# Will this change to a Trainium2 kernel pass its check?

The kernel runs 3 model parts in a row (internvit, dcn, santa) on the 8 cores of one Trainium2 chip. It is written with Tile and Bass and kept as a source tree under src/, which a build step joins into one file. The check builds it, runs it in the instruction-level simulator with the race detector on, and compares the outputs with a reference. The source before the change passes.

## The change

~~~diff
--- a/src/internvit/front.py
+++ b/src/internvit/front.py
@@ -56,12 +56,12 @@
         6: [lambda: vectors(env, units.plain)],
         17: [lambda: env.exchange.scatter(sb["iv_mixr0"][:], sb["iv_mixT"][:, 0])],
         19: [lambda: proj.residual(env, 0, units.plain)],
-        21: [lambda: fold.gain(env)],
-        22: [lambda: proj.residual(env, 1, units.plain)],
-        23: folds,
-        25: [first.project, lambda: env.stream.enter("iv_attend0", depth=8, behind="proj0")],
-        28: [first.center],
-        30: [first.send],
+        22: [first.project, lambda: env.stream.enter("iv_attend0", depth=8, behind="proj0")],
+        23: [lambda: fold.gain(env)],
+        24: [first.center],
+        26: [first.send],
+        28: [lambda: proj.residual(env, 1, units.plain)],
+        29: folds,
     }
     for k in range(TICKS):
         units.tick(k)
--- a/src/internvit/plan.py
+++ b/src/internvit/plan.py
@@ -51,6 +51,6 @@
     out += halves("iv_part", [128, 8, 8, 64], BF16, down, ("dcn_first", "sa_norm"))
     out += halves("iv_recv", [128, 8, 512], BF16, ("iv_proj1", "dcn_deep2"), finish)
     out += halves("iv_yT", [128, 8, 64], BF16, finish, ("sa_norm", "sa_norm"))
-    out += halves("iv_rows", [64, 1024], BF16, ("sa_norm", "sa_norm"), ("sa_finish", "sa_finish"))
+    out += halves("iv_rows", [64, 1024], BF16, ("dcn_deep2", "sa_norm"), ("sa_finish", "sa_finish"))
     return out
 
--- a/src/schedule.py
+++ b/src/schedule.py
@@ -35,7 +35,7 @@
         weights = iv_weights.weights(ins) + dcn_weights.weights(ins) + sa_weights.weights(ins)
         bufs = consts.buffers(STAGES[0], STAGES[-1]) + vectors.buffers(STAGES[0], STAGES[-1])
         bufs += iv_plan.buffers() + dcn_plan.buffers() + sa_plan.buffers()
-        bufs += [landing.buffer("sa_norm", "sa_finish") for landing in LANDING.values()]
+        bufs += [landing.buffer("dcn_deep2" if n == "y0_0" else "sa_norm", "sa_finish") for n, landing in LANDING.items()]
         bufs += [b for w in weights for b in w.buffers()]
         env = Env(tc, ins, outs, Arena(pool, STAGES, bufs), Banks(psum))
         env.stream.add(iv_weights.first_loads(ins), weights)
@@ -51,12 +51,13 @@
         with env.exchange.open([sb[n][:] for n in ("dcn_xT", "dcn_hid1r", "dcn_x1r")], 3, "third"):
             second_perceptron(env)
             dcn_columns(env)
-        with env.exchange.open([sb["sa_hall"][:], sb["iv_recv1"][:]], 2, "fourth"):
+        with env.exchange.open([sb["sa_hall"][:], sb["iv_recv1"][:], sb["y0_0"][:]], 3, "fourth"):
             send_part(env, 1)
+            send_rows(env, "y0_0", "iv_rows0", [finish.turn_rows(env, 0, env.banks.ring(7))])
             columns, deep = dcn_tokens(env)
             sa_norm.apply(env, env.banks.ring(6, 7))
             env.exchange.gather(sb["sa_hall"][:], sb["sa_h"][:], "R p c t -> S p R c t")
-        with env.exchange.open([sb["sa_recv"][:]] + [sb[n][:] for n in LANDING], 5, "fifth"):
+        with env.exchange.open([sb[n][:] for n in ("sa_recv", "y0_1", "y1", "y2")], 4, "fifth"):
             santa(env, rows_of_y0_and_y1(env, columns, deep))
 def setup(env):
     env.tables.use(LN_EXP)
@@ -76,13 +77,13 @@
 def first_perceptron(env):
     ring, small = (0, 1, 2, 3, 4, 5), env.banks.ring(6, 7)
     second = front.Project(env, 1, small)
+    mlp.up(env, 0, ring, (0, 1))
     second.project()
-    mlp.up(env, 0, ring, (0,))
     env.stream.enter("iv_attend0", "iv_proj0", "iv_proj1", "iv_up0", depth=4, behind="proj1")
+    mlp.up(env, 0, ring, (2,))
     second.center()
-    mlp.up(env, 0, ring, (1,))
+    mlp.up(env, 0, ring, (3,))
     second.send()
-    mlp.up(env, 0, ring, (2, 3))
     mlp.down(env, 0, ring)
     send_part(env, 0)
 def second_perceptron(env):
@@ -112,17 +113,14 @@
     dcn_rest.join(env, columns, deep, sa_config.MINE)
     return columns, deep
 def rows_of_y0_and_y1(env, columns, deep):
-    turned = [finish.turn_rows(env, 0, env.banks.ring(6))]
     finish.total(env, 1, env.banks.ring(7))
     for others in sa_config.OTHERS:
         dcn_rest.join(env, columns, deep, others)
-    turned.append(finish.turn_rows(env, 1, env.banks.ring(7)))
-    return turned + dcn_output.turn_rows(env, env.banks.ring(3, 4))
-def send_rows(env, turned):
-    for name, rows, banks in (("y0_0", "iv_rows0", turned[:1]), ("y0_1", "iv_rows1", turned[1:2]), ("y1", "dcn_rows", turned[2:])):
-        for g, ps in enumerate(banks):
-            env.nc.scalar.copy(env.sb[rows][:, g * 1024 : (g + 1) * 1024], ps[:].rearrange("p c d -> p (c d)"))
-        send(env, name, rows)
+    return [finish.turn_rows(env, 1, env.banks.ring(7))] + dcn_output.turn_rows(env, env.banks.ring(3, 4))
+def send_rows(env, name, rows, turned):
+    for g, ps in enumerate(turned):
+        env.nc.scalar.copy(env.sb[rows][:, g * 1024 : (g + 1) * 1024], ps[:].rearrange("p c d -> p (c d)"))
+    send(env, name, rows)
 def send(env, name, rows):
     slots = [LANDING[name].slot(env.sb, rank) for rank in range(CORES)]
     env.exchange.send_to_zero(slots, env.sb[name][:], env.sb[rows][:])
@@ -132,14 +130,14 @@
     warm.keep(env, 5, 10, sb["sa_wup_0"][:, 0, 0:512])
     sa_mlp.up(env, ring, range(1))
     env.stream.enter("sa_norm", "sa_up", "sa_down", depth=4)
-    send_rows(env, turned)
+    send_rows(env, "y0_1", "iv_rows1", turned[:1])
+    send_rows(env, "y1", "dcn_rows", turned[1:])
     sa_mlp.up(env, ring, range(1, 8))
     sa_mlp.down(env, (0, 1, 2, 3, 4, 5))
     env.exchange.scatter(sb["sa_recv"][:], sb["sa_part"][:].rearrange("p s n t -> p s (n t)"))
-    store(env, [(LANDING["y0_0"], env.outs[0], CUTS[0]), (LANDING["y0_1"], env.outs[0], CUTS[1])])
+    store(env, [(LANDING["y0_0"], env.outs[0], CUTS[0]), (LANDING["y0_1"], env.outs[0], CUTS[1]), (LANDING["y1"], env.outs[1], CUTS[0])])
     warm.keep(env, 6, 14, sb["sa_wdown_0"][:, 0, 0:512])
     sa_finish.total(env, env.banks.ring(7))
-    store(env, [(LANDING["y1"], env.outs[1], CUTS[0])], "sa_total")
     sa_finish.rows(env, small)
     send(env, "y2", "sa_rows")
     store(env, [(LANDING["y2"], env.outs[2], [(0, 24, 0)])])
~~~

## Review

No result has been printed yet; the change moves the send of y0_0 into the fourth exchange and reorders projection work. In which order does src/schedule.py issue the exchanges, the sends and the stage entries before the change?

~~~text
$ cat -n src/schedule.py | sed -n '1,80p'
1	from contextlib import ExitStack
2	from src.common import consts, vectors, warm
3	from src.common.arena import Arena
4	from src.common.banks import Banks
5	from src.common.env import Env
6	from src.common.kinds import ENG, PSUM
7	from src.common.tables import LN_EXP
8	from src.common.outputs import Landing, store
9	from src.common.rank import CORES
10	from src.common.tokens import CUTS
11	from src.dcn import config as dcn_config
12	from src.dcn import first as dcn_first
13	from src.dcn import output as dcn_output
14	from src.dcn import plan as dcn_plan
15	from src.dcn import rest as dcn_rest
16	from src.dcn import weights as dcn_weights
17	from src.internvit import config as iv_config
18	from src.internvit import finish, front, mlp, qkv
19	from src.internvit import plan as iv_plan
20	from src.internvit import weights as iv_weights
21	from src.santa import config as sa_config
22	from src.santa import finish as sa_finish
23	from src.santa import mlp as sa_mlp
24	from src.santa import norm as sa_norm
25	from src.santa import plan as sa_plan
26	from src.santa import weights as sa_weights
27	STAGES = ["load", "iv_norm", "iv_attend0", "iv_proj0", "iv_proj1", "iv_up0", "iv_down0"]
28	STAGES += ["iv_up1", "iv_finish0", "iv_down1", "dcn_first", "dcn_deep2", "dcn_cross1", "dcn_deep3", "dcn_join"]
29	STAGES += ["sa_norm", "sa_up", "sa_down", "sa_finish"]
30	LANDING = {n: Landing(n, rows, width) for n, rows, width in (("y0_0", 64, 1024), ("y0_1", 64, 1024), ("y1", 64, 2048), ("y2", 24, 2048))}
31	def run(tc, ins, outs):
32	    with ExitStack() as stack:
33	        pool = stack.enter_context(tc.tile_pool(name="arena", bufs=1))
34	        psum = stack.enter_context(tc.tile_pool(name="banks", bufs=1, space=PSUM))
35	        weights = iv_weights.weights(ins) + dcn_weights.weights(ins) + sa_weights.weights(ins)
36	        bufs = consts.buffers(STAGES[0], STAGES[-1]) + vectors.buffers(STAGES[0], STAGES[-1])
37	        bufs += iv_plan.buffers() + dcn_plan.buffers() + sa_plan.buffers()
38	        bufs += [landing.buffer("sa_norm", "sa_finish") for landing in LANDING.values()]
39	        bufs += [b for w in weights for b in w.buffers()]
40	        env = Env(tc, ins, outs, Arena(pool, STAGES, bufs), Banks(psum))
41	        env.stream.add(iv_weights.first_loads(ins), weights)
42	        sb = env.sb
43	        stack.enter_context(tc.manual_schedule(engines={ENG.PE, ENG.Activation, ENG.DVE, ENG.Pool}))
44	        setup(env)
45	        with env.exchange.open([sb["iv_mixr0"][:], sb["iv_mixr1"][:], sb["iv_h2all0"][:]], 3, "first"):
46	            units = front.keys_and_values(env)
47	            folds = [lambda: dcn_first.fold(env, "dcn_wd1"), lambda: dcn_first.fold(env, "dcn_wc0"), lambda: dcn_first.bias_plus_one(env)]
48	            front.attention(env, units, folds)
49	        with env.exchange.open([sb["iv_h2all1"][:], sb["iv_recv0"][:]], 2, "second"):
50	            first_perceptron(env)
51	        with env.exchange.open([sb[n][:] for n in ("dcn_xT", "dcn_hid1r", "dcn_x1r")], 3, "third"):
52	            second_perceptron(env)
53	            dcn_columns(env)
54	        with env.exchange.open([sb["sa_hall"][:], sb["iv_recv1"][:]], 2, "fourth"):
55	            send_part(env, 1)
56	            columns, deep = dcn_tokens(env)
57	            sa_norm.apply(env, env.banks.ring(6, 7))
58	            env.exchange.gather(sb["sa_hall"][:], sb["sa_h"][:], "R p c t -> S p R c t")
59	        with env.exchange.open([sb["sa_recv"][:]] + [sb[n][:] for n in LANDING], 5, "fifth"):
60	            santa(env, rows_of_y0_and_y1(env, columns, deep))
61	def setup(env):
62	    env.tables.use(LN_EXP)
63	    env.stream.enter("load", depth=8)
64	    iv_weights.early_columns(env)
65	    qkv.prepare(env)
66	    for page, prefix, names in (
67	        (0, "internvit", iv_config.VECTORS),
68	        (0, "dcn", dcn_config.VECTORS),
69	        (1, "dcn", dcn_config.MORE_VECTORS),
70	        (1, "santa", sa_config.VECTORS),
71	    ):
72	        for v in names:
73	            env.vectors.load(page, f"{prefix}_{v}", env.ins[f"{prefix}_{v}"][:], env.nc.gpsimd)
74	    iv_weights.own_rows(env)
75	    env.stream.enter("iv_norm", depth=8)
76	def first_perceptron(env):
77	    ring, small = (0, 1, 2, 3, 4, 5), env.banks.ring(6, 7)
78	    second = front.Project(env, 1, small)
79	    second.project()
80	    mlp.up(env, 0, ring, (0,))
~~~

The second half of src/schedule.py, from line 81 on, is not yet printed in full. In which order do the perceptrons, the deep tokens, the row sends and the stores stand there?

~~~text
$ cat -n src/schedule.py | sed -n '81,145p'
81	    env.stream.enter("iv_attend0", "iv_proj0", "iv_proj1", "iv_up0", depth=4, behind="proj1")
82	    second.center()
83	    mlp.up(env, 0, ring, (1,))
84	    second.send()
85	    mlp.up(env, 0, ring, (2, 3))
86	    mlp.down(env, 0, ring)
87	    send_part(env, 0)
88	def second_perceptron(env):
89	    ring, small = (0, 1, 2, 3, 4, 5), env.banks.ring(6, 7)
90	    mlp.up(env, 1, ring)
91	    finish.total(env, 0, small)
92	    env.exchange.gather(env.sb["dcn_xT"][:], env.sb["iv_yT0"][:], "R p c t -> S p R c t")
93	    mlp.down(env, 1, ring)
94	def send_part(env, half):
95	    env.exchange.scatter(env.sb[f"iv_recv{half}"][:], env.sb[f"iv_part{half}"][:].rearrange("p s n t -> p s (n t)"))
96	def dcn_columns(env):
97	    ring = env.banks.ring(0, 1, 2, 3, 4, 5)
98	    sb = env.sb
99	    dcn_first.own_columns(env)
100	    dcn_first.deep(env, ring)
101	    env.exchange.scatter(sb["dcn_hid1r"][:], sb["dcn_hid1"][:])
102	    dcn_first.cross(env, ring)
103	    env.exchange.scatter(sb["dcn_x1r"][:], sb["dcn_x1"][:])
104	def dcn_tokens(env):
105	    ring, small = env.banks.ring(0, 1, 2, 3, 4, 5), env.banks.ring(6, 7)
106	    dcn_rest.deep2(env, ring)
107	    env.stream.enter("iv_down0", "iv_up1", "iv_finish0", "iv_down1", "dcn_first", "dcn_deep2", depth=8, behind="dcn_wd2")
108	    columns = dcn_rest.cross1(env, ring, small)
109	    env.stream.enter("dcn_cross1", depth=8, behind="dcn_wc1")
110	    deep = dcn_rest.deep3(env, ring)
111	    env.stream.enter("dcn_deep3", "dcn_join", depth=8, behind="dcn_wd3")
112	    dcn_rest.join(env, columns, deep, sa_config.MINE)
113	    return columns, deep
114	def rows_of_y0_and_y1(env, columns, deep):
115	    turned = [finish.turn_rows(env, 0, env.banks.ring(6))]
116	    finish.total(env, 1, env.banks.ring(7))
117	    for others in sa_config.OTHERS:
118	        dcn_rest.join(env, columns, deep, others)
119	    turned.append(finish.turn_rows(env, 1, env.banks.ring(7)))
120	    return turned + dcn_output.turn_rows(env, env.banks.ring(3, 4))
121	def send_rows(env, turned):
122	    for name, rows, banks in (("y0_0", "iv_rows0", turned[:1]), ("y0_1", "iv_rows1", turned[1:2]), ("y1", "dcn_rows", turned[2:])):
123	        for g, ps in enumerate(banks):
124	            env.nc.scalar.copy(env.sb[rows][:, g * 1024 : (g + 1) * 1024], ps[:].rearrange("p c d -> p (c d)"))
125	        send(env, name, rows)
126	def send(env, name, rows):
127	    slots = [LANDING[name].slot(env.sb, rank) for rank in range(CORES)]
128	    env.exchange.send_to_zero(slots, env.sb[name][:], env.sb[rows][:])
129	def santa(env, turned):
130	    ring, small = (0, 1, 2, 5), env.banks.ring(6, 7)
131	    sb = env.sb
132	    warm.keep(env, 5, 10, sb["sa_wup_0"][:, 0, 0:512])
133	    sa_mlp.up(env, ring, range(1))
134	    env.stream.enter("sa_norm", "sa_up", "sa_down", depth=4)
135	    send_rows(env, turned)
136	    sa_mlp.up(env, ring, range(1, 8))
137	    sa_mlp.down(env, (0, 1, 2, 3, 4, 5))
138	    env.exchange.scatter(sb["sa_recv"][:], sb["sa_part"][:].rearrange("p s n t -> p s (n t)"))
139	    store(env, [(LANDING["y0_0"], env.outs[0], CUTS[0]), (LANDING["y0_1"], env.outs[0], CUTS[1])])
140	    warm.keep(env, 6, 14, sb["sa_wdown_0"][:, 0, 0:512])
141	    sa_finish.total(env, env.banks.ring(7))
142	    store(env, [(LANDING["y1"], env.outs[1], CUTS[0])], "sa_total")
143	    sa_finish.rows(env, small)
144	    send(env, "y2", "sa_rows")
145	    store(env, [(LANDING["y2"], env.outs[2], [(0, 24, 0)])])
~~~

src/schedule.py takes its Arena from src/common/arena.py, and the change widens the life of iv_rows0 and of the landing of y0_0. How does the arena place buffers by stage?

~~~text
$ cat -n src/common/arena.py | sed -n '1,61p'
1	import random
2	from src.common.kinds import size_of
3	ALIGN = 64
4	SMALL = 2048
5	PROLOGUE = 2
6	LIMIT = 207 * 1024
7	class Buf:
8	    def __init__(self, name, shape, dtype, first, last, need=None, early=None):
9	        self.name, self.shape, self.dtype, self.first, self.last = name, list(shape), dtype, first, last
10	        self.need, self.early = need, early
11	    def bytes(self):
12	        n = size_of(self.dtype)
13	        for d in self.shape[1:]:
14	            n *= d
15	        return -(-n // ALIGN) * ALIGN
16	class Plan:
17	    def __init__(self, bufs, stages, seed):
18	        self.at = {s: i for i, s in enumerate(stages)}
19	        self.stages = stages
20	        self.placed, self.offset, self.born = [], {}, {}
21	        fixed = [b for b in bufs if b.first is not None]
22	        random.Random(seed).shuffle(fixed)
23	        fixed.sort(key=lambda b: (self.at[b.last] < PROLOGUE, -b.bytes()))
24	        fits = all(self.put(b, self.at[b.first]) for b in fixed)
25	        born, self.lateness = 0, 0 if fits else float("inf")
26	        for b in bufs if fits else ():
27	            if b.first is None:
28	                tries = range(max(born, self.at[b.early]), self.at[b.need] + 1)
29	                born = next((s for s in tries if self.put(b, s)), len(stages))
30	                self.lateness += born * b.bytes() if born < len(stages) else float("inf")
31	    def put(self, b, born):
32	        last, n = self.at[b.last], b.bytes()
33	        assert born <= last, b.name
34	        busy = sorted((o, o + m) for o, m, lo, hi in self.placed if lo <= last and born <= hi)
35	        gaps, end = [], 0
36	        for o, e in busy + [(LIMIT, LIMIT)]:
37	            if o - end >= n:
38	                gaps.append((end, o))
39	            end = max(end, e)
40	        if not gaps:
41	            return False
42	        spot = gaps[-1][1] - n if n < SMALL and b.first is not None else gaps[0][0]
43	        self.placed.append((spot, n, born, last))
44	        self.offset[b.name], self.born[b.name] = spot, self.stages[born]
45	        return True
46	def best_plan(bufs, stages, tries=200):
47	    plan = min((Plan(bufs, stages, seed) for seed in range(tries)), key=lambda p: p.lateness)
48	    assert plan.lateness < float("inf"), "arena: no plan fits"
49	    return plan
50	class Arena:
51	    def __init__(self, pool, stages, bufs):
52	        self.pool = pool
53	        self.bufs = {b.name: b for b in bufs}
54	        assert len(self.bufs) == len(bufs), "two buffers of one name"
55	        self.plan = best_plan(bufs, stages)
56	        self.tiles = {}
57	    def __getitem__(self, name):
58	        if name not in self.tiles:
59	            b = self.bufs[name]
60	            self.tiles[name] = self.pool.tile(b.shape, b.dtype, name=name, tag=name, offset=self.plan.offset[name])
61	        return self.tiles[name]
~~~

The arena shares bytes purely by stage range. Open hazards: bytes of y0_0 and iv_rows0 from dcn_deep2 on, bank 7, and weights of mlp.up. In src/internvit/front.py the change moves first.project ahead of residual 1 and the folds. Which calls and which ring stand behind the moved steps?

~~~text
$ cat -n src/internvit/front.py | sed -n '1,71p'
1	from src.common import warm
2	from src.internvit import fold, norm_in, proj, qkv
3	from src.internvit.scores import TICKS, Attention
4	class Project:
5	    def __init__(self, env, half, ring):
6	        self.env, self.half, self.ring = env, half, ring
7	    def project(self):
8	        proj.project(self.env, self.half, self.ring)
9	        self.norm = proj.Norm(self.env, self.half, self.ring)
10	    def center(self):
11	        self.norm.center()
12	    def send(self):
13	        self.norm.scale()
14	        sb, half = self.env.sb, self.half
15	        self.env.exchange.gather(sb[f"iv_h2all{half}"][:], sb[f"iv_h2{half}"][:], "R p c t -> S p R c t")
16	        proj.keep(self.env, half)
17	def vectors(env, ring):
18	    for page in (0, 1):
19	        env.vectors.turn(page, ring)
20	    proj.scaled_biases(env)
21	    fold.bias(env, ring)
22	def keys_and_values(env):
23	    turns, mms = env.banks.ring(4, 5, 6, 7), env.banks.ring(2, 3)
24	    warm.keep(env, 0, 14, env.sb["iv_x1"][:, 0:512])
25	    units = Attention(env)
26	    units.plain = env.banks.ring(0, 1)
27	    norm_in.normalize(env, 0)
28	    pairs = norm_in.turn_rows(env, turns)
29	    norm_in.spread(env, 0, pairs)
30	    norm_in.normalize(env, 1)
31	    qkv.keys_queries(env, 0, mms)
32	    pairs = norm_in.turn_rows(env, turns)
33	    for i in (0, 1):
34	        units.row_maxima(0, i, 0)
35	    first = qkv.Values(env, 0, mms)
36	    first.multiply()
37	    first.store()
38	    norm_in.spread(env, 1, pairs)
39	    for i in (2, 3):
40	        units.row_maxima(0, i, 0)
41	    qkv.keys_queries(env, 1, mms)
42	    for i in range(4):
43	        units.row_maxima(1, i, 0)
44	    second = qkv.Values(env, 1, mms)
45	    for i in range(4):
46	        units.row_maxima(0, i, 1)
47	        second.multiply((i,))
48	    units.plain = env.banks.ring(0, 1, 2, 3)
49	    units.begin()
50	    second.store()
51	    return units
52	def attention(env, units, folds):
53	    sb = env.sb
54	    first = Project(env, 0, units.plain)
55	    steps = {
56	        6: [lambda: vectors(env, units.plain)],
57	        17: [lambda: env.exchange.scatter(sb["iv_mixr0"][:], sb["iv_mixT"][:, 0])],
58	        19: [lambda: proj.residual(env, 0, units.plain)],
59	        21: [lambda: fold.gain(env)],
60	        22: [lambda: proj.residual(env, 1, units.plain)],
61	        23: folds,
62	        25: [first.project, lambda: env.stream.enter("iv_attend0", depth=8, behind="proj0")],
63	        28: [first.center],
64	        30: [first.send],
65	    }
66	    for k in range(TICKS):
67	        units.tick(k)
68	        for step in steps.get(k, []):
69	            step()
70	    units.finish()
71	    env.exchange.scatter(sb["iv_mixr1"][:], sb["iv_mixT"][:, 1])
~~~

The attention steps call proj.residual, proj.project and proj.Norm, whose bodies have not been printed. Which tiles do these functions read and write, on which engines, and what does the project step need from the residuals?

~~~text
$ cat -n src/internvit/proj.py | sed -n '1,40p'
1	from src.common.kinds import BF16, repeat
2	from src.common.matmul import accumulate
3	from src.common.norms import ColumnNorm
4	from src.common.tokens import OWN
5	from src.common.transpose import turn
6	from src.internvit.config import CHUNKS, EPS
7	def scaled_biases(env):
8	    nc, sb, vec = env.nc, env.sb, env.vectors
9	    nc.vector.tensor_mul(sb["iv_lsb_a"][:], vec.cols("internvit_ls_a"), vec.cols("internvit_b_o"))
10	    nc.vector.tensor_mul(sb["iv_lsb_m"][:], vec.cols("internvit_ls_m"), vec.cols("internvit_b_down"))
11	def residual(env, half, ring):
12	    nc, sb = env.nc, env.sb
13	    ps = ring.next([128, CHUNKS, OWN], BF16)
14	    for c in range(CHUNKS):
15	        turn(env, ps[:, c, :], sb["iv_own"][:, half, c * 128 : (c + 1) * 128])
16	    nc.vector.tensor_add(sb[f"iv_xb{half}"][:], ps[:], repeat(sb["iv_lsb_a"][:], 2, OWN))
17	    nc.vector.tensor_add(sb[f"iv_xbb{half}"][:], sb[f"iv_xb{half}"][:], repeat(sb["iv_lsb_m"][:], 2, OWN))
18	def project(env, half, ring):
19	    nc, sb, vec = env.nc, env.sb, env.vectors
20	    ps = ring.next([128, CHUNKS, OWN])
21	    for m in range(CHUNKS):
22	        first = accumulate(nc, ps[:, m, :], [(env.stream.chunk("iv_wo", r)[:, m * 128 : (m + 1) * 128], sb[f"iv_mixr{half}"][:, r, :]) for r in range(8)])
23	        if m == 0:
24	            env.order.mark(f"proj{half}", first)
25	    tmp = sb[f"iv_tmp{half}"]
26	    nc.vector.tensor_mul(tmp[:], ps[:], vec.spread("internvit_ls_a", OWN))
27	    nc.vector.tensor_add(sb[f"iv_x1{half}"][:], tmp[:], sb[f"iv_xb{half}"][:])
28	def keep(env, half):
29	    sb = env.sb
30	    env.nc.vector.tensor_add(sb[f"iv_x1b{half}"][:], sb[f"iv_tmp{half}"][:], sb[f"iv_xbb{half}"][:])
31	class Norm:
32	    def __init__(self, env, half, ring):
33	        x1, c, sq, inv, self.h2 = (env.sb[f"iv_{n}{half}"][:] for n in ("x1", "c", "sq", "inv_m", "h2"))
34	        self.columns = ColumnNorm(env, x1, ring.next([128, 2, OWN]), inv, c, sq, EPS)
35	    def center(self):
36	        self.columns.mean()
37	        self.columns.squares()
38	    def scale(self):
39	        self.columns.variance()
40	        self.columns.scale(self.h2)
~~~

The change edits the iv_rows line of src/internvit/plan.py, of whose other lines only the few around it in the diff have been printed. Which first and last stages do the internvit buffers have, in particular those that the moved steps read?

~~~text
$ cat -n src/internvit/plan.py | sed -n '1,55p'
1	from src.common.arena import Buf
2	from src.common.kinds import BF16, F32
3	def halves(name, shape, dtype, first, last):
4	    return [Buf(f"{name}{b}", shape, dtype, first[b], last[b]) for b in (0, 1)]
5	def buffers():
6	    out = [
7	        Buf("iv_h", [128, 4, 1024], BF16, "iv_norm", "iv_norm"),
8	        Buf("iv_stats", [128, 8, 2, 6], F32, "iv_norm", "iv_norm"),
9	        Buf("iv_mv", [128, 8, 2], F32, "iv_norm", "iv_norm"),
10	        Buf("iv_rstd", [128, 8, 2], F32, "iv_norm", "iv_norm"),
11	        Buf("iv_hT", [128, 8, 1024], BF16, "iv_norm", "iv_norm"),
12	        Buf("iv_wq", [128, 8, 128], BF16, "load", "iv_norm"),
13	        Buf("iv_wk", [128, 8, 128], BF16, "load", "iv_norm"),
14	        Buf("iv_wv", [128, 8, 128], BF16, "load", "iv_norm"),
15	        Buf("iv_bv", [128, 128], BF16, "load", "iv_norm"),
16	        Buf("iv_early_raw", [128, 18], BF16, "load", "iv_norm"),
17	        Buf("iv_early", [128, 18], F32, "load", "iv_norm"),
18	        Buf("iv_v", [128, 8, 256], BF16, "load", "iv_proj0"),
19	        Buf("iv_mixT", [128, 2, 8, 64], BF16, "iv_attend0", "iv_down0"),
20	        Buf("iv_own", [64, 2, 1024], BF16, "load", "iv_proj0"),
21	        Buf("iv_lsb_a", [128, 8], F32, "load", "iv_proj1"),
22	        Buf("iv_lsb_m", [128, 8], F32, "load", "iv_proj1"),
23	        Buf("iv_bm", [128, 8], BF16, "iv_norm", "iv_norm"),
24	        Buf("iv_bup", [128, 4], F32, "iv_norm", "iv_up1"),
25	    ]
26	    out += [Buf("iv_inv", [128, 2, 512], F32, "iv_attend0", "iv_proj0")]
27	    out += [Buf(f"iv_pt{i}", [128, 512], BF16, "iv_attend0", "iv_proj0") for i in range(4)]
28	    out += [Buf(f"iv_tops{u}", [128, 4, 2], F32, "load", "iv_proj0") for u in range(4)]
29	    out += [Buf(f"iv_x{t}", [128, 1024], BF16, "load", "iv_norm") for t in range(8)]
30	    for h in (0, 1):
31	        out += [
32	            Buf(f"iv_q{h}", [128, 1024], BF16, "load", "iv_proj0"),
33	            Buf(f"iv_k{h}", [128, 1024], BF16, "load", "iv_proj0"),
34	            Buf(f"iv_max{h}", [128, 4, 65], BF16, "load", "iv_proj0"),
35	        ]
36	    proj, up, down, finish = (("iv_proj0", "iv_proj1"), ("iv_up0", "iv_up1"), ("iv_down0", "iv_down1"), ("iv_finish0", "sa_norm"))
37	    normed = ("iv_proj0", "iv_down0")
38	    out += halves("iv_mixr", [128, 8, 64], BF16, ("load", "load"), proj)
39	    out += halves("iv_xb", [128, 8, 64], F32, ("iv_attend0", "iv_attend0"), normed)
40	    out += halves("iv_xbb", [128, 8, 64], F32, ("iv_attend0", "iv_attend0"), normed)
41	    out += halves("iv_x1", [128, 8, 64], BF16, proj, normed)
42	    out += halves("iv_x1b", [128, 8, 64], F32, proj, finish)
43	    out += halves("iv_c", [128, 8, 64], BF16, proj, normed)
44	    out += halves("iv_sq", [128, 8, 64], BF16, proj, normed)
45	    out += halves("iv_tmp", [128, 8, 64], F32, proj, finish)
46	    out += halves("iv_inv_m", [128, 2, 64], F32, proj, normed)
47	    out += halves("iv_h2", [128, 8, 64], BF16, proj, down)
48	    out += halves("iv_h2all", [128, 8, 8, 64], BF16, ("load", "iv_proj1"), up)
49	    for m in range(4):
50	        out += [Buf(f"iv_hid{b}_{m}", [128, 512], BF16, up[b], down[b]) for b in (0, 1)]
51	    out += halves("iv_part", [128, 8, 8, 64], BF16, down, ("dcn_first", "sa_norm"))
52	    out += halves("iv_recv", [128, 8, 512], BF16, ("iv_proj1", "dcn_deep2"), finish)
53	    out += halves("iv_yT", [128, 8, 64], BF16, finish, ("sa_norm", "sa_norm"))
54	    out += halves("iv_rows", [64, 1024], BF16, ("sa_norm", "sa_norm"), ("sa_finish", "sa_finish"))
55	    return out
~~~

The change reorders mlp.up pieces around the stage entry of iv_up0 in first_perceptron, and the weight tables are still unseen. By which stage is each internvit weight needed, and at which does it end?

~~~text
$ cat -n src/internvit/weights.py | sed -n '1,27p'
1	from src.common.kinds import ds, repeat
2	from src.common.stream import Weight
3	from src.common.tokens import CUTS
4	def first_loads(ins):
5	    x = [(f"iv_x{t}", ins["internvit_x"][t * 128 : (t + 1) * 128, :]) for t in range(8)]
6	    w = [(f"iv_w{n}", ins[f"internvit_w_{n}"][:, :].rearrange("(p c) n -> p c n", c=8)) for n in "kqv"]
7	    return x[:4] + w + x[4:]
8	def weights(ins):
9	    return [
10	        Weight("iv_wo", ins["internvit_w_o"], "iv_proj0", "iv_proj1"),
11	        Weight("iv_wup", ins["internvit_w_up"], "iv_up0", "iv_up1", per=2),
12	        Weight("iv_wdown", ins["internvit_w_down"], "iv_down0", "iv_down1"),
13	    ]
14	def early_columns(env):
15	    nc, ins, raw = env.nc, env.ins, env.sb["iv_early_raw"]
16	    for i, n in enumerate(("g_a", "b_a")):
17	        nc.scalar.dma_start(out=raw[:, 8 * i : 8 * i + 8], in_=ins[f"internvit_{n}"][:].rearrange("(p c) -> p c", c=8))
18	    for i, n in enumerate(("b_k", "b_q")):
19	        nc.scalar.dma_start(out=raw[:, 16 + i : 17 + i], in_=ins[f"internvit_{n}"][:].unsqueeze(1))
20	    nc.scalar.dma_start(out=env.sb["iv_bv"][:], in_=repeat(ins["internvit_b_v"][:], 0, 128))
21	    nc.vector.tensor_copy(env.sb["iv_early"][:], raw[:])
22	def own_rows(env):
23	    me = env.rank.on(env.nc.gpsimd)
24	    x = env.ins["internvit_x"]
25	    for b in (0, 1):
26	        for first, n, row in CUTS[b]:
27	            env.nc.gpsimd.dma_start(out=env.sb["iv_own"][first : first + n, b, :], in_=x[ds(me * n + row, n), :])
~~~

iv_wup is needed by iv_up0. Norm takes one ring tile at project that center and scale use later, so ring turns between ticks 22 and 26 matter. Which ring tiles do the ticks take?

~~~text
$ cat -n src/internvit/scores.py | sed -n '1,79p'
1	from src.common import softmax
2	from src.common.tokens import CUTS, pick
3	from src.internvit.config import SCALE
4	UNITS = [(0, 0), (0, 1), (1, 0), (1, 1)]
5	TICKS = 8 * len(UNITS)
6	MAXIMA = {i: (1, i, 1) for i in range(4)}
7	MAXIMA.update({4 + i: (2, i // 2, i % 2) for i in range(8)})
8	MAXIMA.update({12 + i: (3, i // 2, i % 2) for i in range(8)})
9	LEAST = {4: 1, 12: 2, 20: 3}
10	SHIFT = {5: 1, 13: 2, 21: 3}
11	DIVIDE = {9: 0, 17: 1, 25: 2}
12	class Attention:
13	    def __init__(self, env):
14	        self.env, self.nc, self.sb = env, env.nc, env.sb
15	        self.plain, self.shifted, self.mixed = env.banks.ring(0, 1, 2, 3), env.banks.ring(4, 5), env.banks.ring(6, 7)
16	        self.scores, self.acc, self.rows = {}, {}, {}
17	    def row_maxima(self, u, i, b):
18	        half, h = UNITS[u]
19	        q, k, t = self.sb[f"iv_q{h}"], self.sb[f"iv_k{h}"], 4 * half + i
20	        ps = self.plain.next([128, 512])
21	        self.nc.tensor.matmul(ps[:], q[:, t * 128 : (t + 1) * 128], k[:, b * 512 : (b + 1) * 512], start=True, stop=True)
22	        softmax.row_max(self.nc, self.sb[f"iv_tops{u}"][:, i, b : b + 1], ps[:])
23	    def least(self, u):
24	        softmax.minus_max(self.nc, self.sb[f"iv_max{UNITS[u][1]}"][:, :, 64:65], self.sb[f"iv_tops{u}"][:])
25	    def turn_maxima(self, u):
26	        ps = self.rows[u] = self.plain.next([65, 4, 128])
27	        for i in range(4):
28	            self.nc.tensor.matmul(ps[:, i, :], self.sb[f"iv_max{UNITS[u][1]}"][:, i, :], self.env.consts.identity[:], start=True, stop=True)
29	    def shift(self, u):
30	        half, h = UNITS[u]
31	        ps = self.rows.pop(u)
32	        self.nc.scalar.copy(self.sb[f"iv_q{h}"][64:65, half * 512 : (half + 1) * 512], ps[64:65].rearrange("p i n -> p (i n)"))
33	    def shifted_scores(self, tick):
34	        u, t = divmod(tick, 8)
35	        half, h = UNITS[u]
36	        ps = self.scores[tick] = self.shifted.next([128, 512])
37	        lhsT, rhs = self.sb[f"iv_k{h}"][:, t * 128 : (t + 1) * 128], self.sb[f"iv_q{h}"][:, half * 512 : (half + 1) * 512]
38	        self.nc.tensor.matmul(ps[:], lhsT, rhs, start=True, stop=True)
39	    def weights(self, tick):
40	        softmax.weights(self.env, self.sb[f"iv_pt{tick % 4}"][:], self.scores.pop(tick)[:], SCALE)
41	    def gather_values(self, tick):
42	        u, t = divmod(tick, 8)
43	        h = UNITS[u][1]
44	        if t == 0:
45	            self.acc[u] = self.mixed.next([128, 512])
46	        lhsT = self.sb["iv_v"][:, t, 128 * h : 128 * h + 128]
47	        self.nc.tensor.matmul(self.acc[u][:], lhsT, self.sb[f"iv_pt{tick % 4}"][:], start=t == 0, stop=t == 7)
48	    def divide(self, u):
49	        half, h = UNITS[u]
50	        acc, inv = self.acc.pop(u), self.sb["iv_inv"]
51	        mine, sums = slice(64 * h, 64 * h + 64), slice(64 - 64 * h, 128 - 64 * h)
52	        softmax.inverse(self.env, inv[mine, 0, :], acc[sums, :], inv[mine, 1, :])
53	        for first, n, row in CUTS[half]:
54	            out = self.sb["iv_mixT"][mine, half, :, first : first + n]
55	            self.nc.vector.tensor_mul(out, pick(acc[mine, :], half, first, n, row), pick(inv[mine, 0, :], half, first, n, row))
56	    def begin(self):
57	        self.least(0)
58	        self.turn_maxima(0)
59	        self.shift(0)
60	        self.shifted_scores(0)
61	    def tick(self, k):
62	        self.weights(k)
63	        if k in SHIFT:
64	            self.shift(SHIFT[k])
65	        if k in DIVIDE:
66	            self.divide(DIVIDE[k])
67	        if k + 1 < TICKS:
68	            self.shifted_scores(k + 1)
69	        if k in LEAST:
70	            self.least(LEAST[k])
71	        if k in MAXIMA:
72	            self.row_maxima(*MAXIMA[k])
73	        if k:
74	            self.gather_values(k - 1)
75	        if k in LEAST:
76	            self.turn_maxima(LEAST[k])
77	    def finish(self):
78	        self.gather_values(TICKS - 1)
79	        self.divide(3)
~~~

The ticks take no plain bank after tick 20. The ring is handed out by env.banks, and the change puts fold.gain between project and center and puts turn_rows on bank 7 in the fourth exchange. How does the ring map its tiles to banks and reuse them?

~~~text
$ cat -n src/common/banks.py | sed -n '1,22p'
1	from src.common.kinds import F32, size_of
2	BANK_BYTES = 2048
3	class Banks:
4	    def __init__(self, pool):
5	        self.pool = pool
6	        self.count = 0
7	    def take(self, bank, shape, dtype=F32):
8	        n = size_of(dtype)
9	        for d in shape[1:]:
10	            n *= d
11	        self.count += 1
12	        tag = f"bank{bank}x{-(-n // BANK_BYTES)}"
13	        return self.pool.tile(list(shape), dtype, name=f"{tag}_{self.count}", tag=tag, offset=bank * BANK_BYTES)
14	    def ring(self, *ids):
15	        return Ring(self, ids)
16	class Ring:
17	    def __init__(self, banks, ids):
18	        self.banks, self.ids, self.turn = banks, ids, 0
19	    def next(self, shape, dtype=F32):
20	        bank = self.ids[self.turn % len(self.ids)]
21	        self.turn += 1
22	        return self.banks.take(bank, shape, dtype)
~~~

The moved step fold.gain now runs at tick 23, after project and before center, and its body is unseen. Which weights and tiles does it read and write, and does it take a bank?

~~~text
$ cat -n src/internvit/fold.py | sed -n '1,13p'
1	from src.common.matmul import accumulate
2	from src.internvit.config import CHUNKS
3	def bias(env, ring):
4	    nc, sb, vec = env.nc, env.sb, env.vectors
5	    nc.vector.tensor_copy(sb["iv_bm"][:], vec.cols("internvit_b_m"))
6	    ps = ring.next([128, 4])
7	    for m in range(4):
8	        accumulate(nc, ps[:, m : m + 1], [(env.stream.chunk("iv_wup", c)[:, m * 128 : (m + 1) * 128], sb["iv_bm"][:, c : c + 1]) for c in range(CHUNKS)])
9	    nc.vector.tensor_add(sb["iv_bup"][:], ps[:], vec.cols("internvit_b_up"))
10	def gain(env):
11	    for c in range(CHUNKS):
12	        w = env.stream.chunk("iv_wup", c)
13	        env.nc.vector.tensor_scalar_mul(w, w, env.vectors.col("internvit_g_m", c))
~~~

fold.gain takes no bank, so Norm keeps its bank until send. The stages give a new hazard: iv_hid0 tiles are born at iv_up0 and iv_wo and iv_mixr1 end at iv_proj1, so they may share bytes, yet mlp.up for parts 0 and 1 now stands ahead of second.project. What does mlp.up write, and on which engines?

~~~text
$ cat -n src/internvit/mlp.py | sed -n '1,25p'
1	from src.common import evac
2	from src.common.pipeline import Group
3	from src.internvit.config import CHUNKS
4	ALL = slice(None)
5	def weights(env, name):
6	    return [env.sb[f"{name}_{i}"][:] for i in range(4)]
7	def up(env, half, banks, parts=range(4)):
8	    nc, sb = env.nc, env.sb
9	    h2, groups = sb[f"iv_h2all{half}"], []
10	    for m in parts:
11	        pairs = [(env.stream.chunk("iv_wup", c)[:, m * 128 : (m + 1) * 128], h2[:, :, c, :]) for c in range(CHUNKS)]
12	        out, bias = sb[f"iv_hid{half}_{m}"][:], sb["iv_bup"][:, m : m + 1]
13	        groups.append(Group([128, 512], [(ALL, pairs)], "act", lambda ps, out=out, bias=bias: evac.gelu(env, out, ps, bias), out))
14	    env.pipeline.run(f"iv_up{half}_{parts[0]}", groups, banks, weights(env, "iv_wup") + [h2[:]], [sb["iv_bup"][:]])
15	def down(env, half, banks):
16	    nc, sb = env.nc, env.sb
17	    part, groups = sb[f"iv_part{half}"], []
18	    hid = [sb[f"iv_hid{half}_{k}"][:] for k in range(4)]
19	    for n in range(CHUNKS):
20	        pairs = [(env.stream.chunk("iv_wdown", k)[:, n * 128 : (n + 1) * 128], hid[k]) for k in range(4)]
21	        engine, out = "act" if n % 2 else "dve", part[:, :, n, :]
22	        def empty(ps, engine=engine, out=out):
23	            return evac.copy(nc, engine, out, ps.rearrange("p (s t) -> p s t", t=64))
24	        groups.append(Group([128, 512], [(ALL, pairs)], engine, empty, part[:]))
25	    env.pipeline.run(f"iv_down{half}", groups, banks, weights(env, "iv_wdown") + hid)
~~~

mlp.up writes iv_hid0 tiles on the activation engine, and its parts run through the pipeline. How does src/common/pipeline.py order its matmuls and evacuations, and does it hold them in a critical section?

~~~text
$ cat -n src/common/pipeline.py | sed -n '1,31p'
1	class Group:
2	    def __init__(self, shape, parts, engine, evacuate, out):
3	        self.shape, self.parts, self.engine, self.evacuate, self.out = shape, parts, engine, evacuate, out
4	class Pipeline:
5	    def __init__(self, env):
6	        self.env = env
7	        self.made = env.tc.alloc_semaphore("groups_made")
8	        self.empty = {e: env.tc.alloc_semaphore(f"groups_emptied_{e}") for e in ("act", "dve")}
9	    def run(self, name, groups, banks, reads, act_reads=()):
10	        nc, made, empty, done = self.env.nc, self.made, self.empty, {}
11	        engines = {"act": nc.scalar, "dve": nc.vector}
12	        counts, last = {"act": 0, "dve": 0}, []
13	        tiles = [self.env.banks.take(b, groups[0].shape) for b in banks[: len(groups)]]
14	        with self.env.tc.tile_critical(name=name, done=done):
15	            for i, g in enumerate(groups):
16	                ps = tiles[i % len(tiles)]
17	                if i >= len(tiles):
18	                    nc.tensor.wait_ge(*last[i - len(tiles)])
19	                for n, (view, pairs) in enumerate(g.parts):
20	                    for j, (lhsT, rhs) in enumerate(pairs):
21	                        mm = nc.tensor.matmul(ps[view], lhsT, rhs, start=j == 0, stop=j == len(pairs) - 1)
22	                mm.then_inc(made, 1)
23	                engines[g.engine].wait_ge(made, i + 1)
24	                counts[g.engine] += 1
25	                g.evacuate(ps[:]).then_inc(empty[g.engine], 1)
26	                last.append((empty[g.engine], counts[g.engine]))
27	                done.setdefault(last[-1], []).append(g.out)
28	            done.setdefault((made, len(groups)), []).extend(reads)
29	            for i, t in enumerate(tiles):
30	                done[last[range(i, len(groups), len(tiles))[-1]]].append(t[:])
31	            done.get((empty["act"], counts["act"]), []).extend(act_reads)
~~~

mlp.up writes the iv_hid0 tiles inside a critical section. Tiles carry explicit offsets, and the order of taking a tile and last using the one below it decides the iv_hid0 hazard. The placement of iv_hid0_0 and iv_hid0_1 against iv_mixr1 is still open, because no offset was printed. Does the build order the changed kernel, or does it stop on a cycle of tile waits?

## Verdict

1. front.py: project moves to tick 22 and residual 1 to 28. scores.py lines 6-10 take no plain bank after tick 20, and fold.gain (fold.py 10-13) takes none, so Norm's bank survives. Half 1's residual is still ahead of second.project. Closed.
2. y0_0 and iv_rows0 now live from dcn_deep2 (schedule.py, plan.py), as iv_recv1 does; the arena keeps them apart from live buffers. The weights should likely still fit; that was not computed, so it is open.
3. Bank 7 is taken through tiles (banks.py 13), whose waits Tile adds.
4. The weightiest risk: mlp.up for parts 0 and 1 now precedes second.project. iv_hid0 is born at iv_up0; iv_mixr1 (plan.py 38) and iv_wo end at iv_proj1. The arena may therefore give them the same bytes, and each iv_hid0 tile and iv_mixr1 have 1024 bytes per partition, packed from the top (arena.py 42). Before, project read iv_mixr1 first. Now the first write of iv_hid0 waits for a later matmul, behind the same critical section on the tensor engine. Nothing guards this; the offsets were not seen, so it is open and weighed as likely to fire: a deadlock at build.

Forecast: deadlock.

## The check

~~~text
tile_stack_internvit_dcn_santa.py: 46 modules, 1288 lines
E   concourse.bass_interp.DeadlockException: Deadlock detected!
E   Tile dcn_wc1_14_1277 (needed by I-6190, InstRemoteWaitInc from src/common/stream.py:37) is waiting for a slot of tag 'dcn_wc1_14' (without tag= or offset=, a tile's tag is its name) of pool 'arena' (bufs=1); live tiles on the bytes of that tag's free slots: iv_wo_0_130, iv_wo_1_131.
E   Tile dcn_wd3_0_1279 (needed by I-6192, InstRemoteWaitInc from src/common/stream.py:37) is waiting for a slot of tag 'dcn_wd3_0' (without tag= or offset=, a tile's tag is its name) of pool 'arena' (bufs=1); live tiles on the bytes of that tag's free slots: iv_wo_6_136, iv_wo_7_137.
E   Tile dcn_wc1_15_1278 (needed by I-6191, InstRemoteWaitInc from src/common/stream.py:37) is waiting for a slot of tag 'dcn_wc1_15' (without tag= or offset=, a tile's tag is its name) of pool 'arena' (bufs=1); live tiles on the bytes of that tag's free slots: iv_wo_2_132, iv_wo_3_133.
E   Tile sa_wup_4_2358 (needed by I-6302, InstRemoteWaitInc from src/common/stream.py:37) is waiting for a slot of tag 'sa_wup_4' (without tag= or offset=, a tile's tag is its name) of pool 'arena' (bufs=1); live tiles on the bytes of that tag's free slots: dcn_wc0_0_150.
E   Tile dcn_wd3_3_2349 (needed by I-6293, InstRemoteWaitInc from src/common/stream.py:37) is waiting for a slot of tag 'dcn_wd3_3' (without tag= or offset=, a tile's tag is its name) of pool 'arena' (bufs=1); live tiles on the bytes of that tag's free slots: iv_wup_2_140, iv_wup_3_141.
E   Tile sa_wup_0_2354 (needed by I-6298, InstRemoteWaitInc from src/common/stream.py:37) is waiting for a slot of tag 'sa_wup_0' (without tag= or offset=, a tile's tag is its name) of pool 'arena' (bufs=1); live tiles on the bytes of that tag's free slots: dcn_wd1_0_146.
E   Tile sa_wup_5_2359 (needed by I-6303, InstRemoteWaitInc from src/common/stream.py:37) is waiting for a slot of tag 'sa_wup_5' (without tag= or offset=, a tile's tag is its name) of pool 'arena' (bufs=1); live tiles on the bytes of that tag's free slots: dcn_wc0_1_151.
E   Tile dcn_wd3_5_2351 (needed by I-6295, InstRemoteWaitInc from src/common/stream.py:37) is waiting for a slot of tag 'dcn_wd3_5' (without tag= or offset=, a tile's tag is its name) of pool 'arena' (bufs=1); live tiles on the bytes of that tag's free slots: iv_wdown_2_144, iv_wdown_3_145.
E   Tile dcn_wd3_4_2350 (needed by I-6294, InstRemoteWaitInc from src/common/stream.py:37) is waiting for a slot of tag 'dcn_wd3_4' (without tag= or offset=, a tile's tag is its name) of pool 'arena' (bufs=1); live tiles on the bytes of that tag's free slots: iv_wdown_0_142, iv_wdown_1_143.
E   Tile sa_wup_1_2355 (needed by I-6299, InstRemoteWaitInc from src/common/stream.py:37) is waiting for a slot of tag 'sa_wup_1' (without tag= or offset=, a tile's tag is its name) of pool 'arena' (bufs=1); live tiles on the bytes of that tag's free slots: dcn_wd1_1_147.
E   Tile dcn_wd3_2_2348 (needed by I-6292, InstRemoteWaitInc from src/common/stream.py:37) is waiting for a slot of tag 'dcn_wd3_2' (without tag= or offset=, a tile's tag is its name) of pool 'arena' (bufs=1); live tiles on the bytes of that tag's free slots: iv_wup_0_138, iv_wup_1_139.
E   Tile sa_wdown_2_2741 (needed by I-6320, InstRemoteWaitInc from src/common/stream.py:37) is waiting for a slot of tag 'sa_wdown_2' (without tag= or offset=, a tile's tag is its name) of pool 'arena' (bufs=1); live tiles on the bytes of that tag's free slots: dcn_wd2_10_164, dcn_wd2_11_165.
E   Tile sa_wdown_1_2740 (needed by I-6319, InstRemoteWaitInc from src/common/stream.py:37) is waiting for a slot of tag 'sa_wdown_1' (without tag= or offset=, a tile's tag is its name) of pool 'arena' (bufs=1); live tiles on the bytes of that tag's free slots: dcn_wd2_8_162, dcn_wd2_9_163.
E   Tile sa_wup_15_2738 (needed by I-6317, InstRemoteWaitInc from src/common/stream.py:37) is waiting for a slot of tag 'sa_wup_15' (without tag= or offset=, a tile's tag is its name) of pool 'arena' (bufs=1); live tiles on the bytes of that tag's free slots: dcn_wd2_5_159.
E   Tile sa_wup_13_2736 (needed by I-6315, InstRemoteWaitInc from src/common/stream.py:37) is waiting for a slot of tag 'sa_wup_13' (without tag= or offset=, a tile's tag is its name) of pool 'arena' (bufs=1); live tiles on the bytes of that tag's free slots: dcn_wd2_3_157.
E   Tile sa_wdown_4_2743 (needed by I-6322, InstRemoteWaitInc from src/common/stream.py:37) is waiting for a slot of tag 'sa_wdown_4' (without tag= or offset=, a tile's tag is its name) of pool 'arena' (bufs=1); live tiles on the bytes of that tag's free slots: dcn_wd2_14_168, dcn_wd2_15_169.
E   Tile sa_wdown_3_2742 (needed by I-6321, InstRemoteWaitInc from src/common/stream.py:37) is waiting for a slot of tag 'sa_wdown_3' (without tag= or offset=, a tile's tag is its name) of pool 'arena' (bufs=1); live tiles on the bytes of that tag's free slots: dcn_wd2_12_166, dcn_wd2_13_167.
E   Tile sa_wdown_0_2739 (needed by I-6318, InstRemoteWaitInc from src/common/stream.py:37) is waiting for a slot of tag 'sa_wdown_0' (without tag= or offset=, a tile's tag is its name) of pool 'arena' (bufs=1); live tiles on the bytes of that tag's free slots: dcn_wd2_6_160, dcn_wd2_7_161.
E   Tile sa_wup_12_2735 (needed by I-6314, InstRemoteWaitInc from src/common/stream.py:37) is waiting for a slot of tag 'sa_wup_12' (without tag= or offset=, a tile's tag is its name) of pool 'arena' (bufs=1); live tiles on the bytes of that tag's free slots: dcn_wd2_2_156.
E   Tile sa_wup_14_2737 (needed by I-6316, InstRemoteWaitInc from src/common/stream.py:37) is waiting for a slot of tag 'sa_wup_14' (without tag= or offset=, a tile's tag is its name) of pool 'arena' (bufs=1); live tiles on the bytes of that tag's free slots: dcn_wd2_4_158.
E   Tile sa_wup_10_2733 (needed by I-6312, InstRemoteWaitInc from src/common/stream.py:37) is waiting for a slot of tag 'sa_wup_10' (without tag= or offset=, a tile's tag is its name) of pool 'arena' (bufs=1); live tiles on the bytes of that tag's free slots: dcn_wd2_0_154.
E   Tile sa_wup_11_2734 (needed by I-6313, InstRemoteWaitInc from src/common/stream.py:37) is waiting for a slot of tag 'sa_wup_11' (without tag= or offset=, a tile's tag is its name) of pool 'arena' (bufs=1); live tiles on the bytes of that tag's free slots: dcn_wd2_1_155.
E   Tile sa_wdown_5_2933 (needed by I-6327, InstRemoteWaitInc from src/common/stream.py:37) is waiting for a slot of tag 'sa_wdown_5' (without tag= or offset=, a tile's tag is its name) of pool 'arena' (bufs=1); live tiles on the bytes of that tag's free slots: dcn_wc1_0_170.
E   Tile sa_wdown_7_2935 (needed by I-6329, InstRemoteWaitInc from src/common/stream.py:37) is waiting for a slot of tag 'sa_wdown_7' (without tag= or offset=, a tile's tag is its name) of pool 'arena' (bufs=1); live tiles on the bytes of that tag's free slots: dcn_wc1_2_172.
E   Tile sa_wdown_6_2934 (needed by I-6328, InstRemoteWaitInc from src/common/stream.py:37) is
~~~

## Finding the cause

The build stopped on a deadlock over tile slots, and the printed part names loads of later stages that wait for iv_wo and other weights, with the end cut off. Which waiting tiles in check.log belong to iv_hid0, iv_rows, y0_0 or another tile that is no stream load?

~~~text
$ grep -rnE 'iv_hid|iv_mixr|y0_0|iv_rows|iv_x|iv_c|iv_sq|iv_h2' check.log
21773:Core 0 deadlocked waiting for tile slot iv_hid0_0_1173 (space=SB, bytes=131072, tag=Some("iv_hid0_0_arena_95")) in instruction I-6174
25149:I-181:  SP DMACopy out=[sym_ap(iv_x0_119)] in=[sym_ap(internvit_x)] queue=qSPDynamicHW mode=Copy oob_is_err=True cce_op=AluOpType.bypass single_packet=False ant_dge_precooked=True  update:S[stream0]+=16 layer=timed_kernel
25150:I-182:  SP DMACopy out=[sym_ap(iv_x1_120)] in=[sym_ap(internvit_x)] queue=qSPDynamicHW mode=Copy oob_is_err=True cce_op=AluOpType.bypass single_packet=False ant_dge_precooked=True  update:S[stream1]+=16 layer=timed_kernel
25151:I-183:  SP DMACopy out=[sym_ap(iv_x2_121)] in=[sym_ap(internvit_x)] queue=qSPDynamicHW mode=Copy oob_is_err=True cce_op=AluOpType.bypass single_packet=False ant_dge_precooked=True  update:S[stream2]+=16 layer=timed_kernel
25152:I-184:  SP DMACopy out=[sym_ap(iv_x3_122)] in=[sym_ap(internvit_x)] queue=qSPDynamicHW mode=Copy oob_is_err=True cce_op=AluOpType.bypass single_packet=False ant_dge_precooked=True  update:S[stream3]+=16 layer=timed_kernel
25156:I-188:  SP DMACopy out=[sym_ap(iv_x4_126)] in=[sym_ap(internvit_x)] queue=qSPDynamicHW mode=Copy oob_is_err=True cce_op=AluOpType.bypass single_packet=False ant_dge_precooked=True  update:S[stream7]+=16 layer=timed_kernel
25158:I-190:  SP DMACopy out=[sym_ap(iv_x5_127)] in=[sym_ap(internvit_x)] queue=qSPDynamicHW mode=Copy oob_is_err=True cce_op=AluOpType.bypass single_packet=False ant_dge_precooked=True  update:S[stream0]+=16 layer=timed_kernel
25160:I-192:  SP DMACopy out=[sym_ap(iv_x6_128)] in=[sym_ap(internvit_x)] queue=qSPDynamicHW mode=Copy oob_is_err=True cce_op=AluOpType.bypass single_packet=False ant_dge_precooked=True  update:S[stream1]+=16 layer=timed_kernel
25162:I-194:  SP DMACopy out=[sym_ap(iv_x7_129)] in=[sym_ap(internvit_x)] queue=qSPDynamicHW mode=Copy oob_is_err=True cce_op=AluOpType.bypass single_packet=False ant_dge_precooked=True  update:S[stream2]+=16 layer=timed_kernel
25270:I-1179:  PE Matmult out=[sym_ap(bank0x1_95_1175)] in=[sym_ap(iv_h2all0_404), sym_ap(iv_wup_0_138)] start_tensor_calc=True stop_tensor_calc=False tile_size=(128, 128) tile_position=(0, 0)  layer=timed_kernel
25271:I-1180:  PE Matmult no_sync_deps=[I-1179] out=[sym_ap(bank0x1_95_1175)] in=[sym_ap(iv_h2all0_404), sym_ap(iv_wup_0_138)] start_tensor_calc=False stop_tensor_calc=False tile_size=(128, 128) tile_position=(0, 0)  layer=timed_kernel
25272:I-1181:  PE Matmult no_sync_deps=[I-1180] out=[sym_ap(bank0x1_95_1175)] in=[sym_ap(iv_h2all0_404), sym_ap(iv_wup_1_139)] start_tensor_calc=False stop_tensor_calc=False tile_size=(128, 128) tile_position=(0, 0)  layer=timed_kernel
25273:I-1182:  PE Matmult no_sync_deps=[I-1181] out=[sym_ap(bank0x1_95_1175)] in=[sym_ap(iv_h2all0_404), sym_ap(iv_wup_1_139)] start_tensor_calc=False stop_tensor_calc=False tile_size=(128, 128) tile_position=(0, 0)  layer=timed_kernel
[cut]
~~~

The message lists waiting tiles first, while the instructions that each engine is stuck on may follow the cut. What does check.log print that is no line of a tile waiting for a slot?

~~~text
$ grep -rnE '^(E  )? *[^T ].*(head|stuck|blocked|deadlock|waiting to|waits for|queue|first_perceptron|schedule.py|engine)' check.log
2:Core 0, ins I-6175, InstRemoteWaitInc from src/common/pipeline.py:14 deadlocked waiting for instruction I-6174, InstRemoteWaitInc from src/common/pipeline.py:14 to start in instruction I-6175
3:Core 0, ins I-6176, InstRemoteWaitInc from src/common/pipeline.py:14 deadlocked waiting for instruction I-6175, InstRemoteWaitInc from src/common/pipeline.py:14 to start in instruction I-6176
4:Core 0, ins I-6177, InstRemoteWaitInc from src/common/pipeline.py:14 deadlocked waiting for instruction I-6176, InstRemoteWaitInc from src/common/pipeline.py:14 to start in instruction I-6177
5:Core 0, ins I-6178, InstRemoteWaitInc from src/common/pipeline.py:14 deadlocked waiting for instruction I-6177, InstRemoteWaitInc from src/common/pipeline.py:14 to start in instruction I-6178
6:Core 0, ins I-6179, InstRemoteWaitInc from src/common/pipeline.py:14 deadlocked waiting for instruction I-6178, InstRemoteWaitInc from src/common/pipeline.py:14 to start in instruction I-6179
7:Core 0, ins I-6180, InstRemoteWaitInc from src/common/pipeline.py:14 deadlocked waiting for instruction I-6179, InstRemoteWaitInc from src/common/pipeline.py:14 to start in instruction I-6180
8:Core 0, ins I-6181, InstRemoteWaitInc from src/common/pipeline.py:14 deadlocked waiting for instruction I-6180, InstRemoteWaitInc from src/common/pipeline.py:14 to start in instruction I-6181
9:Core 0, ins I-6182, InstRemoteWaitInc from src/common/pipeline.py:14 deadlocked waiting for instruction I-6181, InstRemoteWaitInc from src/common/pipeline.py:14 to start in instruction I-6182
10:Core 0, ins I-6183, InstRemoteWaitInc from src/common/pipeline.py:14 deadlocked waiting for instruction I-6182, InstRemoteWaitInc from src/common/pipeline.py:14 to start in instruction I-6183
11:Core 0, ins I-6184, InstNoOp from src/common/pipeline.py:14 deadlocked waiting for instruction I-6175, InstRemoteWaitInc from src/common/pipeline.py:14 to start in instruction I-6184
12:Core 0, ins I-6184, InstNoOp from src/common/pipeline.py:14 deadlocked waiting for instruction I-6179, InstRemoteWaitInc from src/common/pipeline.py:14 to start in instruction I-6184
13:Core 0, ins I-6184, InstNoOp from src/common/pipeline.py:14 deadlocked waiting for instruction I-6183, InstRemoteWaitInc from src/common/pipeline.py:14 to start in instruction I-6184
14:Core 0, ins I-6184, InstNoOp from src/common/pipeline.py:14 deadlocked waiting for instruction I-6176, InstRemoteWaitInc from src/common/pipeline.py:14 to start in instruction I-6184
15:Core 0, ins I-6184, InstNoOp from src/common/pipeline.py:14 deadlocked waiting for instruction I-6180, InstRemoteWaitInc from src/common/pipeline.py:14 to start in instruction I-6184
16:Core 0, ins I-6184, InstNoOp from src/common/pipeline.py:14 deadlocked waiting for instruction I-6177, InstRemoteWaitInc from src/common/pipeline.py:14 to start in instruction I-6184
[cut]
~~~

The log shows iv_hid0_0_1173 waiting for its slot at I-6174 in the first up section, with later waits chained behind it. Which live tiles does the log name on the bytes of iv_hid0_0, iv_hid0_1 and the other tiles waiting for slots that are no weights?

~~~text
$ grep -rnE 'Tile (iv_|y0|y1|sa_h|dcn_[^w]).* is waiting for a slot' check.log
32140:E   Tile iv_hid0_0_1173 (needed by I-6174, InstRemoteWaitInc from src/common/pipeline.py:14) is waiting for a slot of tag 'iv_hid0_0' (without tag= or offset=, a tile's tag is its name) of pool 'arena' (bufs=1); live tiles on the bytes of that tag's free slots: iv_mixr1_403.
~~~

The slot list, which starts with dcn_wc1_14_1277, also holds a wait of iv_hid0_0_1173 in arena. Which other tile slots does core 0 report as waited for, so that a second hid tile or another early tile shows up beside it?

~~~text
$ grep -rnE '^Core 0 deadlocked waiting for tile slot' check.log
21748:Core 0 deadlocked waiting for tile slot dcn_wc1_14_1277 (space=SB, bytes=524288, tag=Some("dcn_wc1_14_arena_95")) in instruction I-6190
21749:Core 0 deadlocked waiting for tile slot dcn_wd3_0_1279 (space=SB, bytes=524288, tag=Some("dcn_wd3_0_arena_95")) in instruction I-6192
21750:Core 0 deadlocked waiting for tile slot dcn_wc1_15_1278 (space=SB, bytes=524288, tag=Some("dcn_wc1_15_arena_95")) in instruction I-6191
21751:Core 0 deadlocked waiting for tile slot sa_wup_4_2358 (space=SB, bytes=262144, tag=Some("sa_wup_4_arena_95")) in instruction I-6302
21752:Core 0 deadlocked waiting for tile slot dcn_wd3_3_2349 (space=SB, bytes=524288, tag=Some("dcn_wd3_3_arena_95")) in instruction I-6293
21753:Core 0 deadlocked waiting for tile slot sa_wup_0_2354 (space=SB, bytes=262144, tag=Some("sa_wup_0_arena_95")) in instruction I-6298
21754:Core 0 deadlocked waiting for tile slot sa_wup_5_2359 (space=SB, bytes=262144, tag=Some("sa_wup_5_arena_95")) in instruction I-6303
21755:Core 0 deadlocked waiting for tile slot dcn_wd3_5_2351 (space=SB, bytes=524288, tag=Some("dcn_wd3_5_arena_95")) in instruction I-6295
21756:Core 0 deadlocked waiting for tile slot dcn_wd3_4_2350 (space=SB, bytes=524288, tag=Some("dcn_wd3_4_arena_95")) in instruction I-6294
21757:Core 0 deadlocked waiting for tile slot sa_wup_1_2355 (space=SB, bytes=262144, tag=Some("sa_wup_1_arena_95")) in instruction I-6299
21758:Core 0 deadlocked waiting for tile slot dcn_wd3_2_2348 (space=SB, bytes=524288, tag=Some("dcn_wd3_2_arena_95")) in instruction I-6292
21759:Core 0 deadlocked waiting for tile slot sa_wdown_2_2741 (space=SB, bytes=524288, tag=Some("sa_wdown_2_arena_95")) in instruction I-6320
21760:Core 0 deadlocked waiting for tile slot sa_wdown_1_2740 (space=SB, bytes=524288, tag=Some("sa_wdown_1_arena_95")) in instruction I-6319
21761:Core 0 deadlocked waiting for tile slot sa_wup_15_2738 (space=SB, bytes=262144, tag=Some("sa_wup_15_arena_95")) in instruction I-6317
21762:Core 0 deadlocked waiting for tile slot sa_wup_13_2736 (space=SB, bytes=262144, tag=Some("sa_wup_13_arena_95")) in instruction I-6315
21763:Core 0 deadlocked waiting for tile slot sa_wdown_4_2743 (space=SB, bytes=524288, tag=Some("sa_wdown_4_arena_95")) in instruction I-6322
21764:Core 0 deadlocked waiting for tile slot sa_wdown_3_2742 (space=SB, bytes=524288, tag=Some("sa_wdown_3_arena_95")) in instruction I-6321
21765:Core 0 deadlocked waiting for tile slot sa_wdown_0_2739 (space=SB, bytes=524288, tag=Some("sa_wdown_0_arena_95")) in instruction I-6318
21766:Core 0 deadlocked waiting for tile slot sa_wup_12_2735 (space=SB, bytes=262144, tag=Some("sa_wup_12_arena_95")) in instruction I-6314
21767:Core 0 deadlocked waiting for tile slot sa_wup_14_2737 (space=SB, bytes=262144, tag=Some("sa_wup_14_arena_95")) in instruction I-6316
21768:Core 0 deadlocked waiting for tile slot sa_wup_10_2733 (space=SB, bytes=262144, tag=Some("sa_wup_10_arena_95")) in instruction I-6312
[cut]
~~~

For SBUF and PSUM tiles placed with offset=, as in arena.py line 60 (auto_bufs, which ignores offset=, aside), docs/trainium-docs/programming-models/02-tile.md has the first write of a tile held back until any tile that was written before on those bytes is used for the last time. Which lines of check.log name the mixr1 tile or the matmuls of second.project that read it, and so tell which use is still outstanding?

~~~text
$ grep -rnE 'TileRelease.*iv_mixr1|iv_mixr1_[0-9]+\)?\]?.*(live|release)|PE Matmult.*iv_mixr1.*start_tensor_calc=True|live tiles on the bytes.*iv_mixr' check.log
32140:E   Tile iv_hid0_0_1173 (needed by I-6174, InstRemoteWaitInc from src/common/pipeline.py:14) is waiting for a slot of tag 'iv_hid0_0' (without tag= or offset=, a tile's tag is its name) of pool 'arena' (bufs=1); live tiles on the bytes of that tag's free slots: iv_mixr1_403.
~~~

The log answered that iv_mixr1_403 is the live tile under iv_hid0_0_1173 and named no other early tile waiting; no line showed which use of it is outstanding. The patch gives the iv_hid0 tiles a birth stage that meets iv_mixr1. Does the build then order first_perceptron, and does the run match the reference?

Line 32140 of check.log says that iv_hid0_0_1173 waits for a slot whose bytes iv_mixr1_403 still holds. In src/internvit/plan.py, line 38 ends iv_mixr1 at iv_proj1 and line 50 bears the iv_hid0 tiles at iv_up0, so the arena may give both the same bytes. The change put mlp.up(env, 0, ring, (0, 1)) ahead of second.project() in first_perceptron. The critical section of pipeline.py line 14 needs the slot of iv_hid0_0, and its own matmuls likely wait for it too: I-6174 waits for that slot, and I-6175 to I-6184 of the section wait in a chain behind it. The matmuls of proj.project that read iv_mixr1 (proj.py line 22) come later on the tensor engine. Each waits for the other. The weight loads in the message likely wait behind this one.

~~~diff
--- a/src/internvit/plan.py
+++ b/src/internvit/plan.py
@@ -47,7 +47,7 @@
     out += halves("iv_h2", [128, 8, 64], BF16, proj, down)
     out += halves("iv_h2all", [128, 8, 8, 64], BF16, ("load", "iv_proj1"), up)
     for m in range(4):
-        out += [Buf(f"iv_hid{b}_{m}", [128, 512], BF16, up[b], down[b]) for b in (0, 1)]
+        out += [Buf(f"iv_hid{b}_{m}", [128, 512], BF16, ("iv_proj1", "iv_up1")[b], down[b]) for b in (0, 1)]
     out += halves("iv_part", [128, 8, 8, 64], BF16, down, ("dcn_first", "sa_norm"))
     out += halves("iv_recv", [128, 8, 512], BF16, ("iv_proj1", "dcn_deep2"), finish)
     out += halves("iv_yT", [128, 8, 64], BF16, finish, ("sa_norm", "sa_norm"))
~~~

The arena keeps the iv_hid0 tiles off iv_mixr1 and iv_wo, so the first section of mlp.up can start before second.project, and the build likely finds an order. The run then likely passes; the remaining doubt is the new placement, which could bear a weight after its first use.

~~~text
tile_stack_internvit_dcn_santa.py: 46 modules, 1288 lines
Relative error of output 0 in the simulator: 3.241e-03
Relative error of output 1 in the simulator: 5.237e-03
Relative error of output 2 in the simulator: 5.907e-03
1 passed
~~~

## Why

In src/schedule.py the change put mlp.up for parts 0 and 1 ahead of second.project(), while src/internvit/plan.py still ended iv_mixr1 at iv_proj1 and bore iv_hid0_0 at iv_up0, so the arena could give both the same bytes. The build stopped: iv_hid0_0_1173, needed by I-6174 of the section at src/common/pipeline.py line 14, waited for a slot on bytes of iv_mixr1_403, which the later matmuls of proj.project read. With the iv_hid0 tiles born at iv_proj1 and the new order kept, the check passed. That patch gave all four iv_hid0 tiles the earlier birth, so the passing run alone does not isolate iv_hid0_0; the printed log names that pair, not the use outstanding. In these runs, mlp.up ahead of second.project failed with iv_hid0_0 born at iv_up0 and held with iv_proj1, while the source before the change, with iv_up0, passed with the projection first.

Read before the verdict: src/schedule.py:1-80, src/schedule.py:81-145, src/common/arena.py:1-61, src/internvit/front.py:1-71, src/internvit/proj.py:1-40, src/internvit/plan.py:1-55, src/internvit/weights.py:1-27, src/internvit/scores.py:1-79, src/common/banks.py:1-22, src/internvit/fold.py:1-13, src/internvit/mlp.py:1-25, src/common/pipeline.py:1-31.
